# Will this change to a Trainium2 kernel pass its check?

The kernel runs 3 model parts in a row (ditxl, bertb, codegen350) on the 8 cores of one Trainium2 chip. It is written with Tile and Bass and kept as a source tree under src/, which a build step joins into one file. The check builds it, runs it in the instruction-level simulator with the race detector on, and compares the outputs with a reference. The source before the change passes.

## The change

~~~diff
--- a/src/bertb/layer.py
+++ b/src/bertb/layer.py
@@ -5,7 +5,7 @@
 from src.codegen350 import loads as codegen, prep
 from src.ditxl import mlp as ditxl
 AF = mybir.ActivationFunctionType
-SENDS = 18
+SENDS = 15
 PE = "S0 S1 S2 S3 T0 S4 T1 S5 T2 X0 T3 T4 T5 X1"
 DVE = "S0 S1 S2 T0 S3 T1 S4 T2 S5 T3 X0 T4 T5 X1"
 def run(c):
--- a/src/bertb/qkv.py
+++ b/src/bertb/qkv.py
@@ -14,9 +14,12 @@
     return c.a.dram("bv_dram", (8 * MY_T, HEADS * (E + 1)), BF)
 def pe(c):
     a, s, pe = c.a, c.s, c.pe
-    pe.wait_ge(s.f_dve, 2)
     x = a["dy"][0:MY_T, 0:D]
-    transposes(c.nc, a.bank16(0)[:, 0 : KT * MY_T], [x[:, 128 * k : 128 * k + 128] for k in range(KT)], a["id_b"]).then_inc(s.bq_pe, 1)
+    for half in (0, 1):
+        pe.wait_ge(s.f_dve, 2 + half)
+        ps = a.bank16(0)[:, 3 * MY_T * half : 3 * MY_T * half + 3 * MY_T]
+        last = transposes(c.nc, ps, [x[:, 128 * k : 128 * k + 128] for k in range(3 * half, 3 * half + 3)], a["id_b"])
+    last.then_inc(s.bq_pe, 1)
     xT = [a["bxT"][:, MY_T * k : MY_T * k + MY_T] for k in range(KT)]
     w = a["bw_qkv"]
     def turned(which, bank):
--- a/src/codegen350/layer.py
+++ b/src/codegen350/layer.py
@@ -2,7 +2,7 @@
 from src.codegen350 import attn, loads, mlp, qkv
 from src.common.blocks import preload
 AF = mybir.ActivationFunctionType
-SENDS = 20
+SENDS = 17
 def run(c):
     loads.rows(c)
     qkv.pool(c)
--- a/src/ditxl/layer.py
+++ b/src/ditxl/layer.py
@@ -5,7 +5,8 @@
 from src.bertb import loads as bertb
 from src.ditxl import attn, gates, ln1, loads, mlp, mod, proj, qkv
 AF = mybir.ActivationFunctionType
-SENDS = 13
+SENDS = 10
+MLP_PE, MLP_DVE = "D0 D1 U0 D2 U1 W U2", "D0 D1 U0 D2 U1 U2"
 ATTN_PE = "Q0 Q1 S0 S1 Q2 T0 S2 Q3 T1 S3 V0 V1 T2 S4 V2 V3 T3 S5 V4 V5 T4 S6 T5 S7 M X0 T6 S8 T7 S9 T8 S10 T9 S11 T10 T11 X1"
 ATTN_ACT = "Q0 E0 Q2 E1 E2 V0 V1 E3 V2 V3 E4 V4 V5 E5 E6 E7 E8 E9 E10 E11"
 ATTN_DVE = "Q1 S0 S1 T0 S2 Q3 T1 S3 T2 S4 T3 S5 T4 S6 T5 S7 M X0 T6 S8 T7 S9 T8 S10 N T9 S11 T10 T11 X1"
@@ -45,9 +46,7 @@
     gates.pe(c, (6, 7))
     proj.pe(c)
     mlp.up_pe(c)
-    mlp.down_pe(c)
-    warm(c, 20, c.a["dw_up"][:, 0, 0:512], bank=2)
-    mlp.sum_pe(c)
+    steps(c, MLP_PE, {"D": mlp.down_pe, "U": mlp.sum_pe, "W": mlp.wait_pe})
 def act(c):
     mod.silu_act(c)
     for n in range(6):
@@ -58,7 +57,8 @@
     proj.act(c)
     preload(c, AF.Gelu_apprx_tanh)
     mlp.up_act(c)
-    mlp.down_act(c)
+    for i in range(3):
+        mlp.down_out(c, i, 1)
 def dve(c):
     mod.silu_dve(c)
     for n in range(2):
@@ -73,6 +73,5 @@
     table["N"] = lambda c: mod.total(c, 18, 54, "dmod_all2", c.s.rx_mod2)
     steps(c, ATTN_DVE, table)
     proj.dve(c)
-    mlp.down_dve(c)
-    mlp.sum_dve(c)
+    steps(c, MLP_DVE, {"D": lambda c, i: mlp.down_out(c, i, 0), "U": mlp.sum_dve})
 
--- a/src/ditxl/mlp.py
+++ b/src/ditxl/mlp.py
@@ -7,6 +7,8 @@
 from src.ditxl.loads import AT
 ALU, AF = mybir.AluOpType, mybir.ActivationFunctionType
 DOWN = (4, 5, 6, 7, 0, 1)
+SUM = (2, 3, 2)
+ORDER = (2, 0, 1)
 def at(n):
     return slice(CHUNK * n, CHUNK * n + CHUNK)
 def up_pe(c):
@@ -39,35 +41,29 @@
         out = c.a["dhidT"][0 : HT[m], m, :].rearrange("p (c r t) -> p r c t", c=6, r=8)[:, 4 * half : 4 * half + 4]
         bias = c.a["cols"][0 : HT[m], COL_UP + m : COL_UP + m + 1]
         c.act.activation(out, ps, AF.Gelu_apprx_tanh, bias=bias).then_inc(c.s.u_act, 1)
-def down_pe(c):
-    c.pe.wait_ge(*landed(c, AT["w_down"]))
-    c.pe.wait_ge(*landed(c, AT["w_down64"]))
-    c.pe.wait_ge(c.s.u_act, 10)
-    c.pe.wait_ge(c.s.d_pool, 2)
-    for q in range(18):
-        piece, n = divmod(q, 3)
+def down_pe(c, i):
+    if i == 0:
+        c.pe.wait_ge(*landed(c, AT["w_down"]))
+        c.pe.wait_ge(*landed(c, AT["w_down64"]))
+        c.pe.wait_ge(c.s.u_act, 10)
+        c.pe.wait_ge(c.s.d_pool, 2)
+    for q in range(6 * i, 6 * i + 6):
         if q >= 6:
-            c.pe.wait_ge(*((c.s.d_act, piece - 1) if n == 1 else (c.s.d_dve, 2 * piece - 3 + n // 2)))
+            c.pe.wait_ge(c.s.d_act if q % 2 else c.s.d_dve, q // 2 - 2)
         for m in range(5):
-            hid = c.a["dhidT"][:, m, 128 * piece : 128 * piece + 128]
-            last = c.pe.matmul(c.a.bank(DOWN[q % 6])[:, 0:CHUNK], hid, c.a["dw_down"][:, m, at(n)], start=m == 0, stop=m == 4)
+            hid = c.a["dhidT"][:, m, 128 * (q % 6) : 128 * (q % 6) + 128]
+            last = c.pe.matmul(c.a.bank(DOWN[q % 6])[:, 0:CHUNK], hid, c.a["dw_down"][:, m, at(ORDER[i])], start=m == 0, stop=m == 4)
         last.then_inc(c.s.d_pe, 1)
-def down_dve(c):
-    for q in range(18):
-        piece, n = divmod(q, 3)
-        if n != 1:
-            c.dve.wait_ge(c.s.d_pe, q + 1)
-            c.dve.tensor_copy(c.a["dsend"][:, piece, at(n)], c.a.bank(DOWN[q % 6])[:, 0:CHUNK]).then_inc(c.s.d_dve, 1)
-def down_act(c):
-    for piece in range(6):
-        q = 3 * piece + 1
-        c.act.wait_ge(c.s.d_pe, q + 1)
-        c.act.copy(c.a["dsend"][:, piece, at(1)], c.a.bank(DOWN[q % 6])[:, 0:CHUNK]).then_inc(c.s.d_act, 1)
+def down_out(c, i, odd):
+    for q in range(6 * i + odd, 6 * i + 6, 2):
+        (c.act if odd else c.dve).wait_ge(c.s.d_pe, q + 1)
+        out, ps = c.a["dsend"][:, q % 6, at(ORDER[i])], c.a.bank(DOWN[q % 6])[:, 0:CHUNK]
+        (c.act.copy if odd else c.dve.tensor_copy)(out, ps).then_inc(c.s.d_act if odd else c.s.d_dve, 1)
 def down_send(c):
-    for piece in range(6):
-        c.pool.wait_ge(c.s.d_dve, 2 * piece + 2)
-        c.pool.wait_ge(c.s.d_act, piece + 1)
-        exchange.send(c, c.a["drecv"][piece::6, :, :], c.a["dsend"][:, piece, :], c.s.rx_rs, rearrange="R (S p) f -> S p R f")
+    for i, rx in enumerate((c.s.rx_rs0, c.s.rx_rs1, c.s.rx_rs2)):
+        c.pool.wait_ge(c.s.d_dve, 3 * i + 3)
+        c.pool.wait_ge(c.s.d_act, 3 * i + 3)
+        exchange.send(c, c.a["drecv"][:, :, at(ORDER[i])], c.a["dsend"][:, :, at(ORDER[i])], rx, rearrange="R (S p) t f -> S (p t) R f")
 def pad(c):
     c.pool.drain()
     c.pool.memset(c.a["dw_down"][64:128, 4, :], 0.0).then_inc(c.s.d_pool, 1)
@@ -81,22 +77,23 @@
     c.pool.tensor_tensor(c.a["dgate2"][:], c.a["dgate5"][:], c.a["dbd"][:], ALU.mult)
     c.pool.drain()
     c.pool.tensor_tensor(c.a["dx1"][:], c.a["dx1"][:], c.a["dgate2"][:], ALU.add).then_inc(c.s.f_pool, 1)
-def sum_pe(c):
-    c.pe.wait_ge(c.s.d_dve, 12)
-    c.pe.wait_ge(c.s.d_act, 6)
-    c.pe.wait_ge(c.s.rx_rs, 6 * exchange.PER_SEND)
-    for n in range(3):
-        for r in range(8):
-            last = c.pe.matmul(c.a.bank(2 + n)[0:MY_T, 0:CHUNK], c.a["id_b"][0:MY_T, 0:MY_T], c.a["drecv"][:, r, at(n)], start=r == 0, stop=r == 7)
-        last.then_inc(c.s.f_pe, 1)
-def sum_dve(c):
-    c.dve.wait_ge(c.s.f_pool, 1)
-    for n in range(3):
-        c.dve.wait_ge(c.s.f_pe, n + 1)
-        c.dve.tensor_tensor(c.a["dtmp"][:], c.a.bank(2 + n)[0:MY_T, 0:CHUNK], c.a["dgate5"][:, at(n)], ALU.mult)
-        c.dve.drain()
-        c.dve.tensor_tensor(c.a["dy"][:, at(n)], c.a["dtmp"][:], c.a["dx1"][:, at(n)], ALU.add).then_inc(c.s.f_dve, 1)
-        c.dve.drain()
+def wait_pe(c):
+    c.pe.wait_ge(c.s.f_dve, 1)
+    warm(c, 8, c.a["dw_up"][:, 0, 0:512], bank=SUM[2])
+def sum_pe(c, i):
+    c.pe.wait_ge((c.s.rx_rs0, c.s.rx_rs1, c.s.rx_rs2)[i], exchange.PER_SEND)
+    for r in range(8):
+        last = c.pe.matmul(c.a.bank(SUM[i])[0:MY_T, 0:CHUNK], c.a["id_b"][0:MY_T, 0:MY_T], c.a["drecv"][:, r, at(ORDER[i])], start=r == 0, stop=r == 7)
+    last.then_inc(c.s.f_pe, 1)
+def sum_dve(c, i):
+    if i == 0:
+        c.dve.wait_ge(c.s.f_pool, 1)
+    c.dve.wait_ge(c.s.f_pe, i + 1)
+    cols = at(ORDER[i])
+    c.dve.tensor_tensor(c.a["dtmp"][:], c.a.bank(SUM[i])[0:MY_T, 0:CHUNK], c.a["dgate5"][:, cols], ALU.mult)
+    c.dve.drain()
+    c.dve.tensor_tensor(c.a["dy"][:, cols], c.a["dtmp"][:], c.a["dx1"][:, cols], ALU.add).then_inc(c.s.f_dve, 1)
+    c.dve.drain()
 def y_all(c):
     return c.a.dram("dy_dram", (T, D), BF)
 def y_send(c):
~~~

## Review

The diff rewrites down_pe, down_send and sum_pe in src/ditxl/mlp.py and puts down_out in place of down_dve and down_act, and its steps tables order the D and U steps. Which banks and semaphores stand around these functions in the unchanged file?

~~~text
$ cat -n src/ditxl/mlp.py | sed -n '1,80p'
1	from concourse import mybir
2	from src.common import exchange
3	from src.common.arena import BF
4	from src.common.blocks import warm
5	from src.common.stream import landed
6	from src.ditxl.config import CHUNK, COL_UP, D, HT, KT, MY_T, T
7	from src.ditxl.loads import AT
8	ALU, AF = mybir.AluOpType, mybir.ActivationFunctionType
9	DOWN = (4, 5, 6, 7, 0, 1)
10	def at(n):
11	    return slice(CHUNK * n, CHUNK * n + CHUNK)
12	def up_pe(c):
13	    h2 = c.a["dh2_all"][:].rearrange("p r (k t) -> p r k t", k=KT)
14	    def product(n, k):
15	        m, half = divmod(n, 2)
16	        w = c.a["dw_up"][:, k, 128 * m : 128 * m + HT[m]]
17	        return c.pe.matmul(c.a.bank(n % 8)[0 : HT[m], 0:CHUNK], w, h2[:, 4 * half : 4 * half + 4, k, :], start=k == 0, stop=k == KT - 1)
18	    c.pe.wait_ge(*landed(c, AT["w_up"]))
19	    c.pe.wait_ge(c.s.p_dve, 7)
20	    c.pe.wait_ge(c.s.p_act, 2)
21	    warm(c, 20, c.a["dw_up"][:, 0, 0:512])
22	    for piece, rx in enumerate((c.s.rx_h2a, c.s.rx_h2b, c.s.rx_h2c)):
23	        c.pe.wait_ge(rx, exchange.PER_SEND)
24	        if piece < 2:
25	            for k in range(3 * piece, 3 * piece + 3):
26	                for n in range(8):
27	                    product(n, k)
28	    for n in range(10):
29	        if n >= 8:
30	            c.pe.wait_ge(c.s.u_act, n - 7)
31	        for k in range(6 if n < 8 else 0, KT):
32	            last = product(n, k)
33	        last.then_inc(c.s.u_pe, 1)
34	def up_act(c):
35	    for n in range(10):
36	        m, half = divmod(n, 2)
37	        c.act.wait_ge(c.s.u_pe, n + 1)
38	        ps = c.a.bank(n % 8)[0 : HT[m], 0:CHUNK].rearrange("p (r c t) -> p r c t", r=4, c=6)
39	        out = c.a["dhidT"][0 : HT[m], m, :].rearrange("p (c r t) -> p r c t", c=6, r=8)[:, 4 * half : 4 * half + 4]
40	        bias = c.a["cols"][0 : HT[m], COL_UP + m : COL_UP + m + 1]
41	        c.act.activation(out, ps, AF.Gelu_apprx_tanh, bias=bias).then_inc(c.s.u_act, 1)
42	def down_pe(c):
43	    c.pe.wait_ge(*landed(c, AT["w_down"]))
44	    c.pe.wait_ge(*landed(c, AT["w_down64"]))
45	    c.pe.wait_ge(c.s.u_act, 10)
46	    c.pe.wait_ge(c.s.d_pool, 2)
47	    for q in range(18):
48	        piece, n = divmod(q, 3)
49	        if q >= 6:
50	            c.pe.wait_ge(*((c.s.d_act, piece - 1) if n == 1 else (c.s.d_dve, 2 * piece - 3 + n // 2)))
51	        for m in range(5):
52	            hid = c.a["dhidT"][:, m, 128 * piece : 128 * piece + 128]
53	            last = c.pe.matmul(c.a.bank(DOWN[q % 6])[:, 0:CHUNK], hid, c.a["dw_down"][:, m, at(n)], start=m == 0, stop=m == 4)
54	        last.then_inc(c.s.d_pe, 1)
55	def down_dve(c):
56	    for q in range(18):
57	        piece, n = divmod(q, 3)
58	        if n != 1:
59	            c.dve.wait_ge(c.s.d_pe, q + 1)
60	            c.dve.tensor_copy(c.a["dsend"][:, piece, at(n)], c.a.bank(DOWN[q % 6])[:, 0:CHUNK]).then_inc(c.s.d_dve, 1)
61	def down_act(c):
62	    for piece in range(6):
63	        q = 3 * piece + 1
64	        c.act.wait_ge(c.s.d_pe, q + 1)
65	        c.act.copy(c.a["dsend"][:, piece, at(1)], c.a.bank(DOWN[q % 6])[:, 0:CHUNK]).then_inc(c.s.d_act, 1)
66	def down_send(c):
67	    for piece in range(6):
68	        c.pool.wait_ge(c.s.d_dve, 2 * piece + 2)
69	        c.pool.wait_ge(c.s.d_act, piece + 1)
70	        exchange.send(c, c.a["drecv"][piece::6, :, :], c.a["dsend"][:, piece, :], c.s.rx_rs, rearrange="R (S p) f -> S p R f")
71	def pad(c):
72	    c.pool.drain()
73	    c.pool.memset(c.a["dw_down"][64:128, 4, :], 0.0).then_inc(c.s.d_pool, 1)
74	    c.pool.wait_ge(c.s.v_pe, 4)
75	    c.pool.memset(c.a["dhidT"][64:128, 4, :], 0.0).then_inc(c.s.d_pool, 1)
76	    c.pool.drain()
77	def residual(c):
78	    c.pool.wait_ge(*landed(c, AT["bd"]))
79	    c.pool.wait_ge(c.s.p_dve, 5)
80	    c.pool.wait_ge(c.s.g_act, 6)
~~~

Lines 9 to 70 show bank DOWN[q % 6] over banks 4, 5, 6, 7, 0, 1, and one semaphore rx_rs for six sends; y_send lies past these lines. The changed ditxl layer gives steps tables with a bare W and digits. How does warm in src/common/blocks.py, imported at line 4, touch a bank, and does that file also hold steps?

~~~text
$ cat -n src/common/blocks.py | sed -n '1,70p'
1	def transposes(nc, out, ins, identity):
2	    last = None
3	    at = 0
4	    for t in ins:
5	        k = t.shape[0]
6	        last = nc.tensor.transpose(out[: t.shape[-1], at : at + k], t, identity[:k, :k])
7	        at += k
8	    return last
9	def accumulate(nc, out, pairs):
10	    last = None
11	    for i, (lhsT, rhs) in enumerate(pairs):
12	        last = nc.tensor.matmul(out, lhsT, rhs, start=i == 0, stop=i == len(pairs) - 1)
13	    return last
14	def by_tiles(nc, outs, lhsT, rhs, n_k):
15	    for k in range(n_k):
16	        for m, out in enumerate(outs):
17	            last = nc.tensor.matmul(out, lhsT(m, k), rhs(m, k), start=k == 0 and m == 0, stop=k == n_k - 1, skip_group_check=True)
18	    return last
19	def warm(c, n, rhs, bank=0):
20	    for _ in range(n):
21	        c.pe.matmul(c.a.bank(bank)[:, 0 : rhs.shape[-1]], c.a["id_b"][:], rhs, start=True, stop=True)
22	def preload(c, func):
23	    c.act.activation(c.a["junk"][:], c.a["mhalf"][:], func)
~~~

Lines 19 to 21 show warm overwriting the named bank with 128-row start and stop products and taking no wait of its own; steps is not defined in this file. The diff's DVE table puts U0, which waits on f_pool, before D2. In which order does the pool of src/ditxl/layer.py run residual and down_send, and where do steps and warm come from?

~~~text
$ cat -n src/ditxl/layer.py | sed -n '1,80p'
1	from src.common import consts
2	from concourse import mybir
3	from src.common.blocks import preload, warm
4	from src.common.order import steps
5	from src.bertb import loads as bertb
6	from src.ditxl import attn, gates, ln1, loads, mlp, mod, proj, qkv
7	AF = mybir.ActivationFunctionType
8	SENDS = 13
9	ATTN_PE = "Q0 Q1 S0 S1 Q2 T0 S2 Q3 T1 S3 V0 V1 T2 S4 V2 V3 T3 S5 V4 V5 T4 S6 T5 S7 M X0 T6 S8 T7 S9 T8 S10 T9 S11 T10 T11 X1"
10	ATTN_ACT = "Q0 E0 Q2 E1 E2 V0 V1 E3 V2 V3 E4 V4 V5 E5 E6 E7 E8 E9 E10 E11"
11	ATTN_DVE = "Q1 S0 S1 T0 S2 Q3 T1 S3 T2 S4 T3 S5 T4 S6 T5 S7 M X0 T6 S8 T7 S9 T8 S10 N T9 S11 T10 T11 X1"
12	def run(c):
13	    loads.first(c)
14	    bertb.early(c)
15	    pool(c)
16	    pe(c)
17	    act(c)
18	    dve(c)
19	def pool(c):
20	    consts.make(c)
21	    qkv.ones(c)
22	    for n in range(2):
23	        ln1.tile_pool(c, n)
24	    mod.first_send(c)
25	    for n in range(2, 6):
26	        ln1.tile_pool(c, n)
27	    qkv.value_pool(c)
28	    mod.second_send(c)
29	    attn.mix_send(c, 0)
30	    gates.pool(c)
31	    attn.mix_send(c, 1)
32	    proj.pool_residual(c)
33	    mlp.pad(c)
34	    proj.pool_rstd(c)
35	    proj.send(c)
36	    mlp.residual(c)
37	    mlp.down_send(c)
38	    c.pool.wait_ge(c.s.tx, SENDS * c.pool.remote_dma_broadcast_local_sem_inc)
39	def pe(c):
40	    mod.first_pe(c)
41	    mod.pack_pe(c)
42	    ln1.columns_pe(c)
43	    steps(c, ATTN_PE, {"Q": qkv.pair_pe, "V": qkv.value_pe, "S": attn.scores_pe, "T": attn.turn_pe, "M": mod.second_pe, "X": attn.mix_pe})
44	    warm(c, 8, c.a["dw_qkv"][:, 0, :, :].rearrange("p w e -> p (w e)"))
45	    gates.pe(c, (6, 7))
46	    proj.pe(c)
47	    mlp.up_pe(c)
48	    mlp.down_pe(c)
49	    warm(c, 20, c.a["dw_up"][:, 0, 0:512], bank=2)
50	    mlp.sum_pe(c)
51	def act(c):
52	    mod.silu_act(c)
53	    for n in range(6):
54	        ln1.tile_act(c, n)
55	    ln1.columns_out(c, (2, 5, 8), True)
56	    steps(c, ATTN_ACT, {"Q": qkv.pair_out, "V": qkv.value_out, "E": attn.exp_act})
57	    gates.act(c, (6, 7))
58	    proj.act(c)
59	    preload(c, AF.Gelu_apprx_tanh)
60	    mlp.up_act(c)
61	    mlp.down_act(c)
62	def dve(c):
63	    mod.silu_dve(c)
64	    for n in range(2):
65	        ln1.tile_dve(c, n)
66	    mod.first_dve(c)
67	    mod.pack_dve(c)
68	    for n in range(2, 6):
69	        ln1.tile_dve(c, n)
70	    mod.total(c, 0, 18, "dmod_all", c.s.rx_mod)
71	    ln1.columns_out(c, (0, 1, 3, 4, 6, 7), False)
72	    table = {"Q": qkv.pair_out, "S": attn.max_dve, "T": attn.turn_dve, "M": mod.second_dve, "X": attn.mix_dve}
73	    table["N"] = lambda c: mod.total(c, 18, 54, "dmod_all2", c.s.rx_mod2)
74	    steps(c, ATTN_DVE, table)
75	    proj.dve(c)
76	    mlp.down_dve(c)
77	    mlp.sum_dve(c)
~~~

Line 36 puts residual ahead of down_send at line 37 on the pool, so no loop closes through f_pool there; steps comes from src/common/order.py and warm from src/common/blocks.py. The diff reorders f_pe, f_dve, d_pe, d_dve and d_act and replaces rx_rs. Who else in src waits on these semaphores?

~~~text
$ grep -rnE '\b(f_pe|f_dve|f_pool|d_pe|d_dve|d_act|d_pool|rx_rs[0-9]?)\b' src
src/ditxl/mlp.py:46:    c.pe.wait_ge(c.s.d_pool, 2)
src/ditxl/mlp.py:50:            c.pe.wait_ge(*((c.s.d_act, piece - 1) if n == 1 else (c.s.d_dve, 2 * piece - 3 + n // 2)))
src/ditxl/mlp.py:54:        last.then_inc(c.s.d_pe, 1)
src/ditxl/mlp.py:59:            c.dve.wait_ge(c.s.d_pe, q + 1)
src/ditxl/mlp.py:60:            c.dve.tensor_copy(c.a["dsend"][:, piece, at(n)], c.a.bank(DOWN[q % 6])[:, 0:CHUNK]).then_inc(c.s.d_dve, 1)
src/ditxl/mlp.py:64:        c.act.wait_ge(c.s.d_pe, q + 1)
src/ditxl/mlp.py:65:        c.act.copy(c.a["dsend"][:, piece, at(1)], c.a.bank(DOWN[q % 6])[:, 0:CHUNK]).then_inc(c.s.d_act, 1)
src/ditxl/mlp.py:68:        c.pool.wait_ge(c.s.d_dve, 2 * piece + 2)
src/ditxl/mlp.py:69:        c.pool.wait_ge(c.s.d_act, piece + 1)
src/ditxl/mlp.py:70:        exchange.send(c, c.a["drecv"][piece::6, :, :], c.a["dsend"][:, piece, :], c.s.rx_rs, rearrange="R (S p) f -> S p R f")
src/ditxl/mlp.py:73:    c.pool.memset(c.a["dw_down"][64:128, 4, :], 0.0).then_inc(c.s.d_pool, 1)
src/ditxl/mlp.py:75:    c.pool.memset(c.a["dhidT"][64:128, 4, :], 0.0).then_inc(c.s.d_pool, 1)
src/ditxl/mlp.py:83:    c.pool.tensor_tensor(c.a["dx1"][:], c.a["dx1"][:], c.a["dgate2"][:], ALU.add).then_inc(c.s.f_pool, 1)
src/ditxl/mlp.py:85:    c.pe.wait_ge(c.s.d_dve, 12)
src/ditxl/mlp.py:86:    c.pe.wait_ge(c.s.d_act, 6)
src/ditxl/mlp.py:87:    c.pe.wait_ge(c.s.rx_rs, 6 * exchange.PER_SEND)
src/ditxl/mlp.py:91:        last.then_inc(c.s.f_pe, 1)
src/ditxl/mlp.py:93:    c.dve.wait_ge(c.s.f_pool, 1)
src/ditxl/mlp.py:95:        c.dve.wait_ge(c.s.f_pe, n + 1)
src/ditxl/mlp.py:98:        c.dve.tensor_tensor(c.a["dy"][:, at(n)], c.a["dtmp"][:], c.a["dx1"][:, at(n)], ALU.add).then_inc(c.s.f_dve, 1)
src/ditxl/mlp.py:103:    c.pool.wait_ge(c.s.f_dve, 3)
src/bertb/qkv.py:17:    pe.wait_ge(s.f_dve, 2)
~~~

The complete list shows d_pe, d_dve, d_act and rx_rs used in src/ditxl/mlp.py alone, with f_dve also awaited at bertb/qkv.py:17 and at mlp.py:103. New names rx_rs0 to rx_rs2 replace rx_rs, and the send's rearrange gains a t axis. Where in src are the send of src/common/exchange.py, steps, the semaphore allocation and the tile placement?

~~~text
$ grep -rnE 'def (send|steps|bank|bank16|landed|__getattr__)|PER_SEND|rx_rs|"(drecv|dsend|dw_up|dy|dhidT|dw_down|dtmp|dgate5|dx1|bxT)": ?|(drecv|dsend|dw_up|dhidT|dw_down) ?=|\b(tile|put|place|alloc)\("(drecv|dsend|dw_up|dy|dhidT|dw_down|dtmp)"' src
src/ditxl/proj.py:19:    c.pe.wait_ge(s.rx_mix, 2 * exchange.PER_SEND)
src/ditxl/proj.py:86:def send(c):
src/ditxl/mlp.py:23:        c.pe.wait_ge(rx, exchange.PER_SEND)
src/ditxl/mlp.py:70:        exchange.send(c, c.a["drecv"][piece::6, :, :], c.a["dsend"][:, piece, :], c.s.rx_rs, rearrange="R (S p) f -> S p R f")
src/ditxl/mlp.py:87:    c.pe.wait_ge(c.s.rx_rs, 6 * exchange.PER_SEND)
src/ditxl/mod.py:59:    v.wait_ge(rx, exchange.PER_SEND)
src/common/arena.py:41:    def bank(self, i, n=1):
src/common/arena.py:43:    def bank16(self, i, n=1):
src/common/stream.py:1:def landed(c, i):
src/common/order.py:2:def steps(c, order, table):
src/common/order.py:23:    def __getattr__(self, name):
src/common/exchange.py:1:PER_SEND = 16
src/common/exchange.py:3:def send(c, out, src, rx, **how):
src/bertb/mlp.py:64:    g.wait_ge(s.rx_x3, exchange.PER_SEND)
src/bertb/attn.py:10:        c.pe.wait_ge(c.s.rx_k, exchange.PER_SEND)
src/bertb/loads.py:1:from src.common.exchange import PER_SEND
src/bertb/loads.py:13:    c.sp.wait_ge(c.s.rx_mix, 2 * PER_SEND)
src/bertb/loads.py:17:    c.sp.wait_ge(c.s.rx_h2c, PER_SEND)
src/bertb/loads.py:24:    c.sp.wait_ge(c.s.rx_k, PER_SEND)
src/bertb/qkv.py:59:    g.wait_ge(s.rx_k, exchange.PER_SEND)
src/codegen350/mlp.py:44:    c.pe.wait_ge(c.s.rx_part, exchange.PER_SEND)
src/codegen350/mlp.py:61:    v.wait_ge(s.rx_sum, exchange.PER_SEND)
src/codegen350/mlp.py:63:def send_parts(c):
src/codegen350/mlp.py:67:def send_slice(c):
src/codegen350/loads.py:2:from src.common.exchange import PER_SEND, PER_SHARED
src/codegen350/loads.py:25:    c.sp.wait_ge(s.rx_x3, PER_SEND)
src/codegen350/qkv.py:2:from src.common.exchange import PER_SEND
src/codegen350/qkv.py:12:    c.dve.wait_ge(c.s.rx_x3, PER_SEND)
~~~

The grep located steps at order.py:2, a name lookup at order.py:23, send at exchange.py:3 and bank at arena.py:41; it showed no placement table, so that stays open. How does steps parse the bare W, and how does the lookup at order.py:23 give rx_rs0, rx_rs1 and rx_rs2 their semaphores?

~~~text
$ cat -n src/common/order.py | sed -n '1,60p'
1	from contextlib import contextmanager
2	def steps(c, order, table):
3	    for step in order.split():
4	        f = table[step[0]]
5	        f(c, int(step[1:])) if step[1:] else f(c)
6	@contextmanager
7	def section(c, name, late=()):
8	    done = {}
9	    c.a.used.clear()
10	    with c.tc.tile_critical(name=name, done=done):
11	        yield
12	        for n, engine in (("pe", c.pe), ("act", c.act), ("dve", c.dve), ("pool", c.pool)):
13	            engine.drain().then_inc(getattr(c.s, f"end_{name}_{n}"), 1)
14	        late = {n: (sem, count) for sem, count, n in late}
15	        used = [t[:] for n, t in c.a.used.items() if n not in late] + [c.a.psum[:]]
16	        for n in ("pe", "act", "dve", "pool"):
17	            done[getattr(c.s, f"end_{name}_{n}"), 1] = used
18	        for n, key in late.items():
19	            done[key] = [c.a.made[n][:]]
20	class Sems:
21	    def __init__(self, tc):
22	        self.__dict__["tc"] = tc
23	    def __getattr__(self, name):
24	        self.__dict__[name] = self.tc.alloc_semaphore(f"k_{name}", fresh=name.startswith("rx"))
25	        return self.__dict__[name]
26	class Ctx:
27	    def __init__(self, tc, arena, ins):
28	        self.tc, self.nc, self.a, self.x = tc, tc.nc, arena, ins
29	        self.pe, self.act, self.dve, self.pool, self.sp = tc.nc.tensor, tc.nc.scalar, tc.nc.vector, tc.nc.gpsimd, tc.nc.sync
30	        self.s = Sems(tc)
31	        self.ring = [getattr(self.s, f"load{i}") for i in range(24)]
~~~

Lines 2 to 5 call a bare W without a number, and lines 23 to 25 allocate each rx name as a fresh semaphore; line 9 and lines 14 to 19 track tiles per section. The placement of dsend, drecv, dw_up and the banks stays open. How does arena.py, which the grep located at lines 41 and 43, place and lend tiles and banks?

~~~text
$ cat -n src/common/arena.py | sed -n '1,70p'
1	from concourse import mybir
2	BF, F32 = mybir.dt.bfloat16, mybir.dt.float32
3	SIZE = {BF: 2, F32: 4}
4	BANK = 512
5	FIRST = 16512
6	SIZES = {"const": 8192, "r1": 36864, "r2": 27648, "r3": 9216, "r4": 20736, "r5": 21888, "r6": 36864, "act": 30720, "kt": 20480}
7	REGIONS, _at = {}, FIRST
8	for _name, _bytes in SIZES.items():
9	    REGIONS[_name] = (_at, _bytes)
10	    _at += _bytes
11	class Arena:
12	    def __init__(self, nc, plans):
13	        self.nc, self.where, self.made, self.used = nc, {}, {}, {}
14	        for plan in plans:
15	            for region, tenants in plan.items():
16	                base, size = REGIONS[region]
17	                for tenant in tenants:
18	                    at = 0
19	                    for name, shape, dtype in tenant:
20	                        assert name not in self.where, name
21	                        self.where[name] = (base + at, shape, dtype)
22	                        n = SIZE[dtype]
23	                        for d in shape[1:]:
24	                            n *= d
25	                        at += -(-n // 32) * 32
26	                    assert at <= size, (region, [t[0] for t in tenant], at, size)
27	        slab = nc.alloc_sbuf_tensor("arena", [128, sum(SIZES.values()) // 2], BF)
28	        assert nc.sbuf_base <= FIRST + sum(SIZES.values()) + 32, (nc.sbuf_base, slab)
29	        self.psum = nc.alloc_psum_tensor("psum", [128, 8 * BANK], F32)
30	    def __getitem__(self, name):
31	        if name not in self.made:
32	            offset, shape, dtype = self.where[name]
33	            self.made[name] = self.nc.alloc_sbuf_tensor_at(name, list(shape), dtype, offset=offset)
34	        self.used[name] = self.made[name]
35	        return self.made[name]
36	    def dram(self, name, shape, dtype):
37	        if name not in self.made:
38	            self.made[name] = self.nc.dram_tensor(name, list(shape), dtype, addr_space="Shared")
39	        self.used[name] = self.made[name]
40	        return self.made[name]
41	    def bank(self, i, n=1):
42	        return self.psum[:, i * BANK : (i + n) * BANK]
43	    def bank16(self, i, n=1):
44	        return self.bank(i, n).bitcast(BF)
~~~

Lines 14 to 25 start each tenant of a region at the region base, so tenants of one region share bytes. Which tenants share regions with dsend, drecv, dw_up, dw_down, dhidT, dtmp, dgate5, dx1, dy and bxT, by the region names that line 6 printed?

~~~text
$ grep -rnE '"(r[1-6]|act|kt|const)": ?\[|\("(dsend|drecv|dw_up|dw_down|dhidT|dtmp|dgate5|dx1|dy|bxT|bw_qkv)",|PLAN\w* ?=|^    +\[\("' src
src/ditxl/plan.py:3:PLAN = {
src/ditxl/plan.py:4:    "r1": [[("dw_mod", (128, 6 * D), BF), ("dw_mod16", (16, 6 * D), BF)]],
src/ditxl/plan.py:5:    "r2": [[("dx", (128, 6, D), BF), ("dhT", (128, KT, T), BF)]],
src/ditxl/plan.py:6:    "r3": [[("dw_qkv", (128, KT, 3, MY_E), BF)]],
src/ditxl/plan.py:7:    "r4": [[("dw_o", (128, KT, D), BF)], [("drecv", (MY_T, 8, D), BF)]],
src/ditxl/plan.py:8:    "r5": [[("dw_up", (128, KT, HID), BF), ("dw_down", (128, 5, D), BF)]],
src/ditxl/plan.py:9:    "r6": [
src/ditxl/plan.py:10:        [("dqk", (72, 2, 2, T), BF), ("dv", (128, 6, 2, E + 1), BF), ("dpT", (128, 2, 6, T), BF), ("dp", (128, 4, T), BF)],
src/ditxl/plan.py:11:        [("dh2_all", (128, 8, KT * MY_T), BF), ("dhidT", (128, 5, T), BF), ("dsend", (128, 6, D), BF)],
src/ditxl/plan.py:13:    "kt": [[("dg_rep", (128, 18, MY_T), BF), ("dgap", (128, 576), BF),
src/ditxl/plan.py:14:            ("dgate2", (MY_T, D), F32), ("dgate5", (MY_T, D), F32), ("dx1", (MY_T, D), F32)]],
src/ditxl/plan.py:15:    "act": [[
src/ditxl/plan.py:16:        ("dy", (MY_T, D), BF),
src/ditxl/plan.py:24:        ("dtmp", (MY_T, CHUNK), F32),
src/common/consts.py:4:PLAN = {
src/common/consts.py:5:    "const": [[
src/bertb/plan.py:4:PLAN = {
src/bertb/plan.py:5:    "r1": [[("bw_up", (128, KT, HM * 128), BF)]],
src/bertb/plan.py:6:    "r2": [[("bw_qkv", (128, 3, KT, D), BF)]],
src/bertb/plan.py:7:    "r3": [[("bw_o", (128, KT, D), BF)]],
src/bertb/plan.py:8:    "r4": [[("bxT3_all", (128, 8, KT * MY_T), BF)]],
src/bertb/plan.py:9:    "r6": [[("bw_down", (128, HM, D), BF)]],
src/bertb/plan.py:10:    "kt": [[
src/bertb/plan.py:14:    "act": [[
src/bertb/plan.py:16:        ("bxT", (128, KT * MY_T), BF), ("bqT", (128, KT, 64), BF), ("bkT", (128, KT * MY_T), BF), ("bv", (MY_T, HEADS, E + 1), BF),
src/codegen350/plan.py:3:PLAN = {
src/codegen350/plan.py:4:    "r1": [[("ckT", (128, TURNED, 128), BF), ("crot", (128, 4, 32, 16), F32), ("cwq2", (128, 2, KT, 128), BF)]],
src/codegen350/plan.py:5:    "r2": [[("ck", (128, I, 2, 256), BF)]],
src/codegen350/plan.py:6:    "r3": [[("cw", (128, 3, KT, 128), BF), ("ccos", (128, 16), BF), ("csin", (128, 16), BF)]],
src/codegen350/plan.py:7:    "r4": [[("bxT3_stays", (128, 2304), BF), ("crows", (B, 768), BF), ("cbd", (B, D), BF)]],
src/codegen350/plan.py:8:    "r5": [[("cw_up", (128, KT, 512), BF), ("cw_down", (128, HM, D), BF), ("cw_o", (128, 2, D), BF)]],
src/codegen350/plan.py:9:    "r6": [[("cv", (128, I, 2, 256), BF)]],
src/codegen350/plan.py:10:    "act": [[
~~~

Plan lines 7 to 11 put drecv over dw_o, dsend and dhidT under bw_down, and dw_up under cw_up; their later loaders stay open. The three sends now carry a 128 by 6 by 384 slice each. Which queue and semaphore counts does send in src/common/exchange.py, line 3, impose on such a shape?

~~~text
$ cat -n src/common/exchange.py | sed -n '1,50p'
1	PER_SEND = 16
2	PER_SHARED = 32
3	def send(c, out, src, rx, **how):
4	    return c.pool.remote_dma_broadcast_einops(out, src, rx, c.s.tx, **how)
5	def gather(c, out, src, rx):
6	    return send(c, out, src, rx, repeat="R p f -> S p R f")
7	def all_to_all(c, out, src, rx):
8	    return send(c, out, src, rx, rearrange="R p S f -> S p R f")
9	def gather_rows(c, out, src, rx):
10	    return send(c, out, src, rx, repeat="R p f -> S (R p) f")
~~~

Lines 3 and 4 forward to remote_dma_broadcast_einops on the pool with c.s.tx; shape limits were not shown. The bertb transposes now overwrite bank 0 in halves, and bw_down lies over dsend by the plan. What runs on bertb's tensor engine before qkv.pe, which banks does it warm, and what do its loads wait for?

~~~text
$ grep -rnE 'warm\(|SENDS|qkv\.(pe|dve|act|pool)|bank(16)?\(|sp\.wait_ge|bq_pe|bq_dve|load\(|^def (early|late|run|pe|rows)|bw_down|bw_qkv' src/bertb
src/bertb/proj.py:17:            last = c.pe.matmul(c.a.bank(bank)[rows, 0:CHUNK], l, r[:, at(n)], start=k == 0, stop=k == n_k - 1)
src/bertb/proj.py:19:def pe(c):
src/bertb/proj.py:24:        transposes(c.nc, a.bank16(5 + half)[:, 0:HALF], ins, a["id_b"]).then_inc(s.bp_pe, 1)
src/bertb/proj.py:30:    warm(c, 12, a["bw_up"][:, 0, 0:512], bank=2)
src/bertb/proj.py:32:    transposes(c.nc, a.bank16(1)[:, 0 : KT * MY_T], [a["bxn"][:, 128 * k : 128 * k + 128] for k in range(KT)], a["id_b"]).then_inc(s.bp_pe, 1)
src/bertb/proj.py:37:        v.tensor_tensor(a["bx1"][:, at(n)], a.bank(bank)[rows, 0:CHUNK], a["bx1"][:, at(n)], ALU.add)
src/bertb/proj.py:44:        v.tensor_copy(a["bmixT"][:, HALF * half : HALF * half + HALF], a.bank16(5 + half)[:, 0:HALF]).then_inc(s.bp_dve, 1)
src/bertb/proj.py:54:        last = v.tensor_scalar(a["bx1T"][:, t], a.bank16(1)[:, t], g, b, op0=ALU.mult, op1=ALU.add)
src/bertb/layer.py:8:SENDS = 18
src/bertb/layer.py:11:def run(c):
src/bertb/layer.py:16:    qkv.pool(c)
src/bertb/layer.py:23:    c.pool.wait_ge(c.s.tx, SENDS * c.pool.remote_dma_broadcast_local_sem_inc)
src/bertb/layer.py:24:    qkv.pe(c)
src/bertb/layer.py:25:    warm(c, 8, c.a["bw_qkv"][:, 0, 0, 0:512])
src/bertb/layer.py:32:    warm(c, 6, c.a["ck"][:, 0, :, :].rearrange("p h f -> p (h f)"), bank=6)
src/bertb/layer.py:33:    preload(c, AF.Exp)
src/bertb/layer.py:36:    preload(c, AF.Gelu_apprx_tanh)
src/bertb/layer.py:39:    qkv.dve(c)
src/bertb/mlp.py:16:        outs = [c.a.bank(3 + i)[:, MY_T * m : MY_T * m + MY_T] for m in range(8)]
src/bertb/mlp.py:23:        ps = c.a.bank(3 + i)[:, 0:WIDE]
src/bertb/mlp.py:28:        c.act.activation(c.a["bhidT"][:, WIDE * i : WIDE * i + WIDE], c.a.bank(3 + i)[:, 0:WIDE], AF.Gelu_apprx_tanh).then_inc(c.s.bu_act, 1)
src/bertb/mlp.py:33:    proj.two_chunks(c, lhsTs, [c.a["bw_down"][:, m, :] for m in range(HM)], OUT).then_inc(c.s.bd_pe, 1)
src/bertb/mlp.py:37:    transposes(c.nc, c.a.bank16(0)[:, 0 : KT * MY_T], ins, c.a["id_b"]).then_inc(c.s.bd_pe, 1)
src/bertb/mlp.py:55:    v.tensor_copy(a["bxT3"][:], a.bank16(0)[:, 0 : KT * MY_T]).then_inc(s.bd_dve, 1)
src/bertb/attn.py:9:        c.pe.wait_ge(c.s.bq_dve, 5)
src/bertb/attn.py:16:        last = c.pe.matmul(c.a.bank(SCORES[m % 4])[at, 0:384], c.a["bqT"][at, m, :], keys[at, :, m, :], start=True, stop=True)
src/bertb/attn.py:20:    softmax.minus_max(c.nc, c.a["bnmax"][:, m : m + 1], c.a.bank(SCORES[m % 4])[:, 0:384], mybir.AxisListType.X).then_inc(c.s.bs_max, 1)
src/bertb/attn.py:23:    softmax.exp(c.nc, c.a["bp"][:, m, :], c.a.bank(SCORES[m % 4])[:, 0:384], c.a["bnmax"][:, m : m + 1]).then_inc(c.s.bs_exp, 1)
src/bertb/attn.py:29:    transposes(c.nc, c.a.bank16(1 + m % 2)[:, 0:384], [p[:, 128 * s : 128 * s + 128] for s in range(3)], c.a["id_b"]).then_inc(c.s.bt_pe, 1)
src/bertb/attn.py:32:    c.dve.tensor_copy(c.a["bpT"][:, m, :], c.a.bank16(1 + m % 2)[:, 0:384]).then_inc(c.s.bt_ev, 1)
src/bertb/attn.py:33:def mix_bank(c, half):
src/bertb/attn.py:34:    return c.a.bank(3 + half)[0:MY_T, 0 : 6 * (E + 1)].rearrange("p (h e) -> p h e", h=6)
src/bertb/attn.py:43:            last = c.pe.matmul(mix_bank(c, half)[:, i, :], c.a["bpT"][:, h // 2, at : at + MY_T], c.a["bv_all"][:, s, h, :], start=s == 0 and i == 0, stop=s == 2, skip_group_check=True)
src/bertb/attn.py:47:    ps, r = mix_bank(c, half), c.a["brinv"][:, 6 * half : 6 * half + 6]
src/bertb/plan.py:6:    "r2": [[("bw_qkv", (128, 3, KT, D), BF)]],
src/bertb/plan.py:9:    "r6": [[("bw_down", (128, HM, D), BF)]],
src/bertb/loads.py:10:def early(c):
src/bertb/loads.py:12:    c.sp.wait_ge(c.s.q_pe, 10)
src/bertb/loads.py:13:    c.sp.wait_ge(c.s.rx_mix, 2 * PER_SEND)
src/bertb/loads.py:15:        issue(c, AT[n], c.a["bw_qkv"][:, i, :, :], w[n])
(65 lines in all)
~~~

Layer lines 24 and 25 show bertb's tensor engine starting with qkv.pe and warming bank 0 after it; loads 13 waits on rx_mix for bw_qkv, while the wait before bw_down was not printed here. Which banks and waits follow the transposes in bertb/qkv.py, and which consumers of dy wait on the semaphores there?

~~~text
$ cat -n src/bertb/qkv.py | sed -n '1,75p'
1	from concourse import mybir
2	from src.common import exchange
3	from src.common.arena import BF
4	from src.common.blocks import by_tiles, transposes
5	from src.common.stream import landed
6	from src.bertb.config import CHUNK, COL_K, COL_Q, D, E, HEADS, KT, MY_T, SCALE
7	from src.bertb.loads import AT
8	ALU = mybir.AluOpType
9	def columns(c, first, n):
10	    return c.a["cols"][:, first : first + n].unsqueeze(2).to_broadcast([128, n, MY_T])
11	def tiles(ap):
12	    return ap.rearrange("p (m t) -> p m t", t=MY_T)
13	def v_all(c):
14	    return c.a.dram("bv_dram", (8 * MY_T, HEADS * (E + 1)), BF)
15	def pe(c):
16	    a, s, pe = c.a, c.s, c.pe
17	    pe.wait_ge(s.f_dve, 2)
18	    x = a["dy"][0:MY_T, 0:D]
19	    transposes(c.nc, a.bank16(0)[:, 0 : KT * MY_T], [x[:, 128 * k : 128 * k + 128] for k in range(KT)], a["id_b"]).then_inc(s.bq_pe, 1)
20	    xT = [a["bxT"][:, MY_T * k : MY_T * k + MY_T] for k in range(KT)]
21	    w = a["bw_qkv"]
22	    def turned(which, bank):
23	        outs = [a.bank(bank)[:, MY_T * m : MY_T * m + MY_T] for m in range(KT)]
24	        by_tiles(c.nc, outs, lambda m, k: w[:, which, k, 128 * m : 128 * m + 128], lambda m, k: xT[k], KT).then_inc(s.bq_pe, 1)
25	    pe.wait_ge(*landed(c, AT["k"]))
26	    pe.wait_ge(s.bq_dve, 1)
27	    turned(1, 1)
28	    pe.wait_ge(*landed(c, AT["v"]))
29	    for n in (0, 1):
30	        for k in range(KT):
31	            last = pe.matmul(a.bank(3 + n)[0:MY_T, 0:CHUNK], xT[k], w[:, 2, k, CHUNK * n : CHUNK * n + CHUNK], start=k == 0, stop=k == KT - 1)
32	        last.then_inc(s.bq_pe, 1)
33	    pe.wait_ge(*landed(c, AT["q"]))
34	    turned(0, 2)
35	def dve(c):
36	    a, s, v = c.a, c.s, c.dve
37	    v.wait_ge(s.bq_pe, 1)
38	    v.tensor_copy(a["bxT"][:], a.bank16(0)[:, 0 : KT * MY_T]).then_inc(s.bq_dve, 1)
39	    v.wait_ge(s.bq_pe, 2)
40	    v.tensor_tensor(tiles(a["bkT"][:]), tiles(a.bank(1)[:, 0 : KT * MY_T]), columns(c, COL_K, KT), ALU.add).then_inc(s.bq_dve, 1)
41	    v.wait_ge(*landed(c, AT["bbv"]))
42	    for n in (0, 1):
43	        v.wait_ge(s.bq_pe, 3 + n)
44	        at = slice(CHUNK * n, CHUNK * n + CHUNK)
45	        ps, bias = (t.rearrange("p (h e) -> p h e", e=E) for t in (a.bank(3 + n)[0:MY_T, 0:CHUNK], a["bbv"][:, at]))
46	        v.tensor_tensor(a["bv"][:, 6 * n : 6 * n + 6, 0:E], ps, bias, ALU.add).then_inc(s.bq_dve, 1)
47	    v.wait_ge(s.bq_pe, 5)
48	    v.wait_ge(s.b_pool, 1)
49	    v.scalar_tensor_tensor(a["bqT"][:, :, 0:MY_T], tiles(a.bank(2)[:, 0 : KT * MY_T]), SCALE, columns(c, COL_Q, KT), op0=ALU.mult, op1=ALU.add).then_inc(s.bq_dve, 1)
50	def pool(c):
51	    a, s, g = c.a, c.s, c.pool
52	    g.memset(a["bqT"][:], 0.0)
53	    g.memset(a["bv"][:, :, E : E + 1], 1.0).then_inc(s.b_pool, 1)
54	    g.wait_ge(s.bq_dve, 2)
55	    exchange.gather(c, a["bkT_all"][:], a["bkT"][:], s.rx_k)
56	    g.wait_ge(s.bq_dve, 4)
57	    g.wait_ge(s.b_pool, 1)
58	    exchange.gather_rows(c, v_all(c)[:, :], a["bv"][:].rearrange("p h e -> p (h e)"), s.rx_v)
59	    g.wait_ge(s.rx_k, exchange.PER_SEND)
60	    g.wait_ge(s.bv_in, 16)
61	def residual(c):
62	    a, g, s = c.a, c.pool, c.s
63	    for n in ("bbo", "bga", "bba", "bbd"):
64	        g.wait_ge(*landed(c, AT[n]))
65	    g.tensor_tensor(a["bt"][:], a["bba"][:], a["bbd"][:], ALU.add)
66	    g.tensor_tensor(a["bx1"][:], a["dy"][0:MY_T, 0:D], a["bbo"][:], ALU.add).then_inc(s.b_pool, 1)
67	def values_sp(c):
68	    c.sp.wait_ge(c.s.rx_v, exchange.PER_SHARED)
69	    c.sp.dma_start(out=c.a["bv_all"][:], in_=v_all(c)[:, :].rearrange("(s p) (h e) -> p s h e", p=128, h=HEADS)).then_inc(c.s.bv_in, 16)
~~~

Lines 17 to 34 show banks 1, 3, 4 and 2 filled after the transposes, whose second half now follows f_dve 3; lines 52 to 56 put the key gather behind bq_dve 2. The residual at line 66 also reads dy. Does the library behind the send at exchange.py:4 refuse a four-axis rearrange?

~~~text
$ grep -rnE 'def remote_dma_broadcast_einops|remote_dma.*(assert|raise)|einops.*(assert|raise|must|support)|(assert|raise).*(einops|rearrange|axes|remote|descriptor|dma_broadcast)|local_sem_inc' lib/concourse
(library or docs, not printed)
~~~

The grep did not show whether the new rearrange is accepted, so that stays open. How does the changed kernel fare in the check?

## Verdict

1. The change sends three column chunks in order 2, 0, 1, replacing six row pieces, and interleaves sums with down products.
2. Deadlock: layer.py:36-37 runs residual before down_send, so f_pool does not await down_send. DVE and tensor orders agree: U0 needs chunk 2 from D0; W needs U0's f_dve. No cycle.
3. Bank 2: warm (blocks.py:19-21) overwrites it without a wait, but wait_pe first awaits f_dve 1, raised after U0's DVE read and drain. U2 follows W on the tensor engine. The down banks (mlp.py:9) exclude 2 and 3.
4. Down banks: for q at least 6, the wait q//2-2 equals the copy count of q-6, separately for DVE and ACT.
5. Early dy: ORDER makes f_dve 2 mean chunks 2 and 0, f_dve 3 chunk 1; the bertb halves need 0, then 1. Line 103's send still awaits 3.
6. Counts: each new rx name gets a fresh semaphore (order.py:24) and one PER_SEND. SENDS falls by three throughout.
7. Rows: (p t) gives 6p+t, equal to piece::6.
8. Open: encoding of the rearrange, race-detector precision on strided columns, the loader over dw_up, and ACT's last bank 1 read, ordered through d_act 9, send and rx_rs2. Each likely holds. The heaviest risk, W over bank 2, is guarded.

Forecast: passes.

## The check

~~~text
tile_stack_ditxl_bertb_codegen350.py: 37 modules, 1624 lines
Relative error of output 0 in the simulator: 2.482e-03
Relative error of output 1 in the simulator: 4.501e-03
Relative error of output 2 in the simulator: 6.042e-03
1 passed
~~~

## What the pass rests on

The changed kernel passed, with errors of 2.482e-03, 4.501e-03 and 6.042e-03 on the three outputs, but the pass does not show which order it needed. The wait in wait_pe stands before warm products into bank 2. Does the check fail when that wait alone is removed?

The wait for f_dve 1 in wait_pe makes the warm products into bank 2 follow the DVE's read of the first chunk sum from the same bank. Without it, the tensor engine reaches W after U1. Its D2 waits ask for copies of D1, and U1 asks for rx_rs1, whose own send asks for d_dve 6; the d_dve counts among these precede the DVE's U0. The rx_rs2 wait follows W, so it cannot protect the read. The race detector should report RaceCondition on PSUM bank 2.

~~~diff
--- a/src/ditxl/mlp.py
+++ b/src/ditxl/mlp.py
@@ -78,7 +78,6 @@
     c.pool.drain()
     c.pool.tensor_tensor(c.a["dx1"][:], c.a["dx1"][:], c.a["dgate2"][:], ALU.add).then_inc(c.s.f_pool, 1)
 def wait_pe(c):
-    c.pe.wait_ge(c.s.f_dve, 1)
     warm(c, 8, c.a["dw_up"][:, 0, 0:512], bank=SUM[2])
 def sum_pe(c, i):
     c.pe.wait_ge((c.s.rx_rs0, c.s.rx_rs1, c.s.rx_rs2)[i], exchange.PER_SEND)
~~~

The build likely succeeds, and the simulator should stop with RaceCondition between a tensor-engine warm product writing bank 2 and the DVE multiplication in sum_dve reading the first chunk sum there.

~~~text
tile_stack_ditxl_bertb_codegen350.py: 37 modules, 1623 lines
E   concourse.bass_interp.WorkerRaceCondition: Worker process crashed during simulation: 1 (exit code 1), 3 (exit code 1), 4 (exit code 1), 6 (exit code 1), 8 (exit code 1)
E   Worker 1 raised bass_rust.PsumBankConflict: PSUM bank conflict (core 0): PE WRITE(psum) and the earlier DVE READ(psum) both use PSUM bank 2, partitions 0-31, and nothing orders them: the earlier instruction is DVE instruction #115 and engine PE is only synchronized with DVE instructions through #114. Two engines may not access one 2048-byte PSUM bank within the same 32-partition quadrant at the same time, reads included and whether or not their bytes overlap (here partitions 0-95 on DVE and 0-127 on PE): the bank is one single-ported RAM per partition and the hardware does not arbitrate. On trn2 the NEFF runs to completion and NRT reports TRAINIUM_NC_ERROR_TYPE_PSUM_COLLISION (NRT_EXEC_COMPLETED_WITH_ERR, code 1004), a colliding read can return corrupted data and a colliding Activation or DVE write is mostly dropped; measured for every pairing of a PE write, an Activation read or write and a DVE read or write in one block, clean across quadrants and across banks. Order the two with a semaphore wait, or put them on different banks. (neuron-cc's scheduler fences such pairs, in a pa
E   Prior Instruction I-1609 : DVE TensorTensor wait:S[k_f_pe]>=1 out=[dt.float32@timed_kernel/dtmp_1563_set:[[384, 96], [1, 384]]] in=[dt.float32@psum_set+1024:[[4096, 96], [1, 384]], dt.float32@timed_kernel/dgate5_326_set+768:[[1152, 96], [1, 384]]] op=AluOpType.mult  layer=timed_kernel
E   Current Instruction I-1248 :  PE Matmult out=[dt.float32@psum_set+1024:[[4096, 128], [1, 512]]] in=[dt.bfloat16@timed_kernel/dw_up_155_set:[[5184, 128], [1, 512]], dt.bfloat16@timed_kernel/id_b_183_set:[[128, 128], [1, 128]]] start_tensor_calc=True stop_tensor_calc=True tile_size=(128, 128) tile_position=(0, 0)  layer=timed_kernel
E   Prior READ AP: PhysicalAccessPattern(ap=[[4096, 96], [1, 384]], offset=1024, dtype=dt.float32, dynamic_ap_info=None, memref='psum', memsetref='psum_set', shape_register=None, bass_ap=None)
E   Current WRITE AP: PhysicalAccessPattern(ap=[[4096, 128], [1, 512]], offset=1024, dtype=dt.float32, dynamic_ap_info=None, memref='psum', memsetref='psum_set', shape_register=None, bass_ap=None)
E   Prior Instruction Traceback:
E     File "test_sim_stack_ditxl_bertb_codegen350.py", line 1161, in test_tile_stack_ditxl_bertb_codegen350
E       _rtest()
E     File "test_sim_stack_ditxl_bertb_codegen350.py", line 867, in test_tile_stack_ditxl_bertb_codegen350
E       _ret = tile_stack_ditxl_bertb_codegen350_kernel(tc, ins, outs)
E     File "src/main.py:7, in tile_stack_ditxl_bertb_codegen350_kernel
E       schedule__program(tc, ins, outs)
E     File "src/schedule.py:16, in schedule__program
E       ditxl_layer__run(c)
E     File "src/ditxl/layer.py:19, in ditxl_layer__run
E       ditxl_layer__dve(c)
E     File "src/ditxl/layer.py:76, in ditxl_layer__dve
E       common_order__steps(c, ditxl_layer__MLP_DVE, {"D": lambda c, i: ditxl_mlp__down_out(c, i, 0), "U": ditxl_mlp__sum_dve})
E     File "src/common/order.py:5, in common_order__steps
E       f(c, int(step[1:])) if step[1:] else f(c)
E     File "src/ditxl/mlp.py:92, in ditxl_mlp__sum_dve
E       c.dve.tensor_tensor(c.a["dtmp"][:], c.a.bank(ditxl_mlp__SUM[i])[0:ditxl_config__MY_T, 0:ditxl_config__CHUNK], c.a["dgate5"][:, cols], ditxl_mlp__ALU.mult)
E   Current Instruction Traceback:
E     File "test_sim_stack_ditxl_bertb_codegen350.py", line 1161, in test_tile_stack_ditxl_bertb_codegen350
E       _rtest()
E     File "test_sim_stack_ditxl_bertb_codegen350.py", line 867, in test_tile_stack_ditxl_bertb_codegen350
E       _ret = tile_stack_ditxl_bertb_codegen350_kernel(tc, ins, outs)
E     File "src/main.py:7, in tile_stack_ditxl_bertb_codegen350_kernel
E       schedule__program(tc, ins, outs)
E     File "src/schedule.py:16, in schedule__program
E       ditxl_layer__run(c)
E     File "src/ditxl/layer.py:17, in ditxl_layer__run
E       ditxl_layer__pe(c)
E     File "src/ditxl/layer.py:49, in ditxl_layer__pe
E       common_order__steps(c, ditxl_layer__MLP_PE, {"D": ditxl_mlp__down_pe, "U": ditxl_mlp__sum_pe, "W": ditxl_mlp__wait_pe})
E     File "src/common/order.py:5, in common_order__steps
E       f(c, int(step[1:])) if step[1:] else f(c)
E     File "src/ditxl/mlp.py:81, in ditxl_mlp__wait_pe
E       common_blocks__warm(c, 8, c.a["dw_up"][:, 0, 0:512], bank=ditxl_mlp__SUM[2])
E     File "src/common/blocks.py:21, in common_blocks__warm
E       c.pe.matmul(c.a.bank(bank)[:, 0 : rhs.shape[-1]], c.a["id_b"][:], rhs, start=True, stop=True)
E   (The other workers' errors are in this exception's `raised`, and on stderr.)
1 failed
~~~

## Why

In src/ditxl/mlp.py, U0 puts the first chunk sum in PSUM bank 2, and sum_dve reads it there. The new W step then writes bank 2 through warm in src/common/blocks.py, which takes no wait of its own. The wait for f_dve 1 in wait_pe orders those products after that read. With the wait the kernel passed; without it, worker 1 raised PsumBankConflict and named the sum_dve read and the warm write in bank 2 as unordered. The runs do not isolate the chunk order, the three sends or bertb's half waits.

In ditxl's MLP, warm products into bank 2 held behind a wait that ordered them after the preceding read there (u_act 10 before the change, f_dve 1 after), and failed once the f_dve 1 wait was removed.

Read before the verdict: src/ditxl/mlp.py:1-80, src/common/blocks.py:1-70, src/ditxl/layer.py:1-80, src/common/order.py:1-60, src/common/arena.py:1-70, src/common/exchange.py:1-50, src/bertb/qkv.py:1-75.
